# Will this change to a Trainium2 kernel pass its check?

The kernel runs 4 model parts in a row (lintf, samvit, mingru, tinystar) on the 8 cores of one Trainium2 chip. It is written with Tile and Bass and kept as a source tree under src/, which a build step joins into one file. The check builds it, runs it in the instruction-level simulator with the race detector on, and compares the outputs with a reference. The source before the change passes.

## The change

~~~diff
--- a/src/common/exchange.py
+++ b/src/common/exchange.py
@@ -5,7 +5,7 @@
 POOL = mybir.EngineType.Pool
 BUFFERS = {
     "state": ("lin_parts",),
-    "kv": ("sam_k", "sam_v"),
+    "window": ("sam_other",),
     "hidden_in": ("sam_hh",),
     "sums": ("sam_recv",),
     "normed": ("min_h",),
--- a/src/common/project.py
+++ b/src/common/project.py
@@ -1,11 +1,11 @@
 from src.common import mm, vectors
 from src.common.arena import bank
 from src.common.kit import P
-def project(k, s, b, w, x, kts, mts, n, bias, residual=None, ready=None, late=False):
-    out = bank(k, b, [P, mts, n])
-    mms = [vectors.bias_mm(k, out[:, m, :], bias, m, n) for m in range(mts)]
-    rest = [(out[:, m, :], *residual(m)) for m in range(mts)] if residual else []
-    product = list(mm.features(lambda m: out[:, m, :], w, x, range(kts), range(mts), ready))
+def project(k, s, b, w, x, kts, mts, n, bias, residual=None, ready=None, late=False, first=0):
+    out, ms = bank(k, b, [P, mts, n]), range(first, first + mts)
+    mms = [vectors.bias_mm(k, out[:, m - first, :], bias, m, n) for m in ms]
+    rest = [(out[:, m - first, :], *residual(m)) for m in ms] if residual else []
+    product = list(mm.features(lambda m: out[:, m - first, :], w, x, range(kts), ms, ready))
     return out, mm.chain(s.pe, mms + (product + rest if late else rest + product))
 def split_sum(k, s, tag, out, b, after):
     m = s.act.copy(k.t[f"{tag}_x2b"][:], out, after=after)
--- a/src/samvit/attention.py
+++ b/src/samvit/attention.py
@@ -9,7 +9,7 @@
     at = slice(PER * g, PER * g + PER)
     out = bank(k, plan.S[g], [P, PER, P])
     mms = [(out[:, i, :], k.t["sam_rev"][:], pb[:, PER * g + i]) for i in range(PER)]
-    mms += [(out[:, i, :], q[:, PER * g + i, :], keys[:, :, PER * g + i, :]) for i in range(PER)]
+    mms += [(out[:, i, :], q[:, PER * g + i, :], keys[:, PER * g + i, :]) for i in range(PER)]
     m = mm.chain(s.pe, mms)
     m = s.dve.tensor_reduce(mx[:, at], out, X, OP.max, negate=True, after=[m])
     for i in range(PER):
--- a/src/samvit/loads.py
+++ b/src/samvit/loads.py
@@ -1,6 +1,6 @@
 from src.common.stream import cols, rows
 def loads(ins):
-    for w in "kvq":
+    for w in "qkv":
         yield [("sam_w" + w, cols(ins["samvit_w_" + w]))]
     yield [("sam_wo", cols(ins["samvit_w_o"]))]
     for i in range(2):
--- a/src/samvit/plan.py
+++ b/src/samvit/plan.py
@@ -3,8 +3,7 @@
     ("const", "sam_rev", [P, P], BF),
     ("odd", "sam_pb", [P, 6, 2, 64], BF),
     ("odd", "sam_h", [P, 6, 64], BF),
-    ("recv", "sam_k", [P, 2, 6, 64], BF),
-    ("recv", "sam_v", [P, 768], BF),
+    ("recv", "sam_other", [P, 6, 64], BF),
     ("odd", "sam_q", [P, 6, P], BF),
     ("odd", "sam_mx", [P, 6], F32),
     ("odd", "sam_p", [P, 6, P], BF),
@@ -16,22 +15,25 @@
     ("odd", "sam_send", [P, 6, 64], BF, "sam_mix"),
     ("odd", "sam_x2", [P, 6, 64], F32),
     ("odd", "sam_a_c", [P, 4, 64], F32, "sam_x2"),
+    ("odd", "sam_all", [P, 6, P], BF, "sam_x2"),
     ("odd", "sam_x2b", [P, 6, 64], BF),
     ("odd", "sam_a_sq", [P, 4, 64], BF, "sam_x2b"),
     ("odd", "sam_sq", [P, 6, 64], BF),
+    ("odd", "sam_y", [P, 6, 64], BF),
+    ("odd", "sam_v", [P, 768], BF, "sam_sq"),
     ("odd", "sam_c", [P, 6, 64], F32),
     ("odd", "sam_a_t", [P, 6, 64], F32, "sam_c"),
     ("odd", "sam_own", [P, 6, 64], F32, "sam_c"),
+    ("odd", "sam_k", [P, 6, P], BF, "sam_c"),
     ("odd", "sam_rstd", [P, 64], F32),
     ("odd", "sam_a_rstd", [P, 64], F32, "sam_rstd"),
-    ("odd", "min_xt", [P, 4, 320], BF, "sam_x2"),
+    ("odd", "min_xt", [P, 4, 320], BF, "sam_p"),
     ("recv", "sam_hh", [P, 2, 6, 64], BF),
     ("recv", "sam_recv", [P, 6, 64], BF),
-    ("odd", "sam_y", [P, 6, 64], BF),
     ("odd", "sam_rows", [64, 768], BF, "sam_q"),
-    ("odd", "lin_rows0", [64, 512], BF, "sam_pt"),
+    ("odd", "lin_rows0", [64, 512], BF, "sam_rinv"),
 ]
-NORM_A, K, V, Q = (4, 5), 6, (7, 4), 5
+NORM_A, Q, K, V = (4, 5), 5, (6, 7), (4, 3)
 S, PT, DEN, MIX = (6, 7), (4, 5), 0, 1
 OUT, NORM_M = 2, (3, 0)
 MLP, ROWS = (4, 5, 6, 7, 1), 2
--- a/src/samvit/project_in.py
+++ b/src/samvit/project_in.py
@@ -5,21 +5,26 @@
 from src.samvit.config import EPS, FOLD, KT, N, SCALE, WIDTH
 def normed(k, s):
     y, h = k.t["lin_y1"], k.t["sam_h"]
-    norm.feature_norm(k, s, "sam_a", y[:], y[:], h, FOLD, WIDTH, EPS, "samvit_g_a", "samvit_b_a", plan.NORM_A, (None, None), idle=(3, 5, plan.K))
+    norm.feature_norm(k, s, "sam_a", y[:], y[:], h, FOLD, WIDTH, EPS, "samvit_g_a", "samvit_b_a", plan.NORM_A, (None, None), idle=(3, 5, plan.Q))
     s.holds(y, h, *(k.t["sam_a_" + n] for n in ("sq", "c", "t", "rstd")), k.t["ones"], k.t[EPS], k.t["cols_samvit"])
+def own_half(k, s):
+    s.pool.tensor_copy(k.t["sam_all"][:, :, 0:N], k.t["sam_h"][:])
+    s.holds(k.t["sam_h"], k.t["sam_all"])
 def keys_values(k, s):
-    h, k_all, v_all, wv = k.t["sam_h"], k.t["sam_k"], k.t["sam_v"], k.w["sam_wv"]
-    out, m = project.project(k, s, plan.K, mm.column_blocks([k.w["sam_wk"]], KT), lambda kt: h[:, kt, :], KT, KT, N, "samvit_b_k")
-    s.act.copy(k_all[:, 0], out, after=[m], last=[k.banks[plan.K]])
-    marks = []
+    h, keys, v, wv = k.t["sam_all"], k.t["sam_k"], k.t["sam_v"], k.w["sam_wv"]
+    ready = s.dve.tensor_copy(h[:, :, N:P], k.t["sam_other"][:])
+    for g in range(2):
+        at = slice(3 * g, 3 * g + 3)
+        w = mm.column_blocks([k.w["sam_wk"]], KT)
+        out, m = project.project(k, s, plan.K[g], w, lambda kt: h[:, kt, :], KT, 3, P, "samvit_b_k", ready=lambda kt: [ready], first=3 * g)
+        s.act.copy(keys[:, at, :], out, after=[m], last=[k.banks[plan.K[g]]])
     for g in range(2):
         b, at = plan.V[g], slice(g * 384, g * 384 + 384)
-        out = bank(k, b, [N, 384])
-        mms = [vectors.bias_row_mm(k, out[:, c * P : (c + 1) * P], "samvit_b_v", 3 * g + c, N) for c in range(3)]
+        out = bank(k, b, [P, 384])
+        mms = [vectors.bias_row_mm(k, out[:, c * P : (c + 1) * P], "samvit_b_v", 3 * g + c, P) for c in range(3)]
         m = mm.chain(s.pe, mms + [(out, h[:, kt, :], wv[:, kt, at]) for kt in range(KT)])
-        marks.append((s.dve.tensor_copy, s.act.copy)[g](v_all[0:N, at], out, after=[m]))
-    s.holds(h, k_all, v_all, k.t["ident"], k.t["vec_samvit"], k.slot_of["sam_wk"], k.slot_of["sam_wv"], *(k.banks[b] for b in plan.V))
-    return marks
+        (s.dve.tensor_copy, s.act.copy)[g](v[:, at], out, after=[m], last=[k.banks[b]])
+    s.holds(h, keys, v, k.t["sam_other"], k.t["ident"], k.t["vec_samvit"], k.slot_of["sam_wk"], k.slot_of["sam_wv"])
 def queries(k, s):
     h, q = k.t["sam_h"], k.t["sam_q"]
     out, m = project.project(k, s, plan.Q, mm.column_blocks([k.w["sam_wq"]], KT), lambda kt: h[:, kt, :], KT, KT, N, "samvit_b_q")
--- a/src/schedule.py
+++ b/src/schedule.py
@@ -87,17 +87,18 @@
 def samvit(k, take):
     with section(k, "sam_norm") as s:
         project_in.normed(k, s)
-    with section(k, "sam_kv") as s:
-        project_in.keys_values(k, s)
-    exchange.pair_swap(k, "kv", [(k.t["sam_k"][:, 1], k.t["sam_k"][:, 0]), (k.t["sam_v"][64:128, :], k.t["sam_v"][0:64, :])])
+    exchange.pair_swap(k, "window", [(k.t["sam_other"][:], k.t["sam_h"][:])])
     take(4)
     with section(k, "sam_q") as s:
+        project_in.own_half(k, s)
         project_in.queries(k, s)
         rows.to_rows(k, s, k.t["lin_y1"], k.t["lin_rows1"][:], lin_plan.REST[1]["rows"])
         s.holds(k.t["lin_rows1"], k.t["lin_y1"])
     outputs.send(k, "y0", 1)
     vectors.load(k, "tinystar", k.pool)
     first_half_mixed(k)
+    with section(k, "sam_kv") as s:
+        project_in.keys_values(k, s)
     with section(k, "sam_attention") as s:
         sam_second.attend(k, s, sam_attention.run(k, s))
     exchange.pair_swap(k, "hidden_in", [(k.t["sam_hh"][:, 1], k.t["sam_hh"][:, 0])])
~~~

## Review

The change replaces the key and value exchange with an exchange of sam_h. In which order do sections, exchanges and weight takes stand ahead of samvit in src/schedule.py?

~~~text
$ cat -n src/schedule.py | sed -n '1,80p'
1	from contextlib import ExitStack
2	from src import outputs, setup
3	from src.common import arena, consts, exchange, rows, tables, vectors
4	from src.common.kit import Kit
5	from src.common.ring import Ring
6	from src.common.section import section
7	from src.common.stream import Stream
8	from src.lintf import loads as lin_loads
9	from src.lintf import mix, norm_in, query, state
10	from src.lintf import plan as lin_plan
11	from src.lintf import second as lin_second
12	from src.mingru import gates, own, stats
13	from src.mingru import loads as min_loads
14	from src.mingru import plan as min_plan
15	from src.mingru import second as min_second
16	from src.samvit import attention as sam_attention
17	from src.samvit import bias as sam_bias
18	from src.samvit import loads as sam_loads
19	from src.samvit import plan as sam_plan
20	from src.samvit import project_in
21	from src.samvit import second as sam_second
22	from src.tinystar import attention as tin_attention
23	from src.tinystar import keys as tin_keys
24	from src.tinystar import loads as tin_loads
25	from src.tinystar import plan as tin_plan
26	from src.tinystar import queries
27	from src.tinystar import second as tin_second
28	SLOTS = 16
29	FLAT = "p a b -> p (a b)"
30	ORDER = [*range(16), 0, 6, 7, 8, 9, 10, 11, 12, 13, 1, 2]
31	PLANS = (consts.PLAN, vectors.PLAN, lin_plan.TENSORS, sam_plan.TENSORS, min_plan.TENSORS, tin_plan.TENSORS)
32	def run(tc, ins, outs):
33	    with ExitStack() as es:
34	        k = Kit(tc, ins, outs)
35	        es.enter_context(arena.placed(k, PLANS, SLOTS, min_plan.APART))
36	        k.gathers = outputs.gathers(k)
37	        es.enter_context(exchange.opened(k, k.gathers))
38	        es.enter_context(tc.manual_schedule())
39	        groups = [*lin_loads.loads(ins), *sam_loads.loads(ins), *min_loads.loads(ins), *tin_loads.loads(ins)]
40	        groups[16:16] = [tin_loads.past(ins, "k"), tin_loads.past(ins, "v")]
41	        take = Stream(k, groups, ORDER).take
42	        pid = setup.first(k, take)
43	        take(3)
44	        sam_bias.load(k, k.sp, pid)
45	        setup.zeros(k)
46	        lintf(k, take)
47	        samvit(k, take)
48	        mingru(k, take)
49	        tinystar(k, take)
50	def lintf(k, take):
51	    with section(k, "lin_in") as s:
52	        state.run(k, s, norm_in.run(k, s, norm_in.stats(k, s)))
53	    exchange.all_gather(k, "state", k.t["lin_parts"][:], k.t["lin_part"][:].rearrange(FLAT), "R p c -> S p R c")
54	    take(6, sent="lin_part")
55	    vectors.load(k, "samvit", k.pool)
56	    vectors.load(k, "mingru", k.pool)
57	    with section(k, "lin_q") as s:
58	        query.run(k, s)
59	    with section(k, "cols_lintf") as s:
60	        vectors.columns(k, s, "lintf", 2)
61	    with section(k, "lin_attend1") as s:
62	        x2 = lin_second.output(k, s, 1, mix.mixed(k, s, 1, mix.state(k, s)))
63	        ready = lin_second.normed(k, s, 1, *x2)
64	        tables.use(k, "gelu")
65	        ring = Ring(*lin_plan.REST[1]["ring"])
66	        lin_second.down(k, s, ring, 1, x2[0], lin_second.up(k, s, ring, ready))
67	    tables.use(k, "ln_exp")
68	    with section(k, "cols_samvit") as s:
69	        vectors.columns(k, s, "samvit", 3)
70	def first_half_mixed(k):
71	    with section(k, "lin_mixed0") as s:
72	        mix.mixed(k, s, 0)
73	def first_half_output(k):
74	    with section(k, "lin_output0") as s:
75	        lin_second.output(k, s, 0, None)
76	def first_half_norm(k):
77	    with section(k, "lin_norm0") as s:
78	        lin_second.normed(k, s, 0, None, None)
79	def first_half_mlp(k):
80	    with section(k, "lin_mlp0") as s:
~~~

src/common/arena.py is the file behind bank in the changed project.py. How are tiles and banks placed, and what does the alias name in a plan row do?

~~~text
$ cat -n src/common/arena.py | sed -n '1,58p'
1	from contextlib import contextmanager
2	from src.common.kit import BF, F32, P
3	PRIVATE = ("const", "recv", "keys")
4	SHARED = ("even", "odd")
5	SLOT = 4608
6	def size_of(shape, dtype):
7	    n = 4 if dtype == F32 else 2
8	    for s in shape[1:]:
9	        n *= s
10	    return (n + 31) // 32 * 32
11	def layout(plans, slots):
12	    end = {r: 0 for r in PRIVATE + SHARED}
13	    spots = {}
14	    for plan in plans:
15	        at = {r: end[r] if r in PRIVATE else 0 for r in end}
16	        for region, name, shape, dtype, *over in plan:
17	            assert name not in spots, name
18	            if over:
19	                spots[name] = spots[over[0]]
20	                continue
21	            spots[name] = (region, at[region])
22	            at[region] += size_of(shape, dtype)
23	        for r in end:
24	            end[r] = max(end[r], at[r])
25	    base, total = {}, slots * SLOT * 2
26	    for r in PRIVATE + SHARED:
27	        base[r], total = total, total + end[r]
28	    return {name: base[region] + at for name, (region, at) in spots.items()}, total
29	def check_apart(plans, spots, apart):
30	    size = {name: size_of(shape, dtype) for plan in plans for _, name, shape, dtype, *_ in plan}
31	    for ones, others in apart:
32	        for a in ones:
33	            for b in others:
34	                assert spots[a] + size[a] <= spots[b] or spots[b] + size[b] <= spots[a], (a, b)
35	@contextmanager
36	def placed(k, plans, slots, apart=()):
37	    nc = k.nc
38	    spots, total = layout(plans, slots)
39	    check_apart(plans, spots, apart)
40	    with nc.sbuf_tensor("arena", [P, total // 2], BF) as arena:
41	        base = nc.lookup_mloc(arena).addr
42	        for plan in plans:
43	            for _, name, shape, dtype, *_ in plan:
44	                k.t[name] = nc.alloc_sbuf_tensor_at(name, list(shape), dtype, offset=base + spots[name])
45	        k.slots = [nc.alloc_sbuf_tensor_at(f"slot{i}", [P, SLOT], BF, offset=base + i * SLOT * 2) for i in range(slots)]
46	        k.banks = [nc.alloc_psum_tensor(f"bank{i}", [P, 512], F32) for i in range(8)]
47	        yield
48	def bank(k, i, shape, dtype=F32, base=0):
49	    n = 1
50	    for s in shape[1:]:
51	        n *= s
52	    ap = k.banks[i][:, :]
53	    if dtype == BF:
54	        ap = ap.bitcast(BF)
55	    ap = ap[base : base + shape[0], 0:n]
56	    if len(shape) == 3:
57	        ap = ap.rearrange("p (a b) -> p a b", a=shape[1])
58	    return ap
~~~

The schedule imports src/common/section.py, the section object used by the changed functions. What does holds do, and how do sections order the engines?

~~~text
$ cat -n src/common/section.py | sed -n '1,40p'
1	from contextlib import contextmanager
2	NAMES = ("pe", "act", "dve", "pool")
3	class Lane:
4	    def __init__(self, name, engine, sem, done):
5	        self.engine, self.sem, self.done, self.n, self.passed = engine, sem, done, 0, {}
6	        self.serial = name == "pool"
7	    def wait(self, *marks):
8	        for lane, n in filter(None, marks):
9	            if self.passed.get(id(lane), 0) < n:
10	                self.engine.wait_ge(lane.sem, n)
11	                self.passed[id(lane)] = n
12	    def count(self, inst, last=()):
13	        inst.then_inc(self.sem, 1)
14	        self.n += 1
15	        if last:
16	            self.done.setdefault((self.sem, self.n), []).extend(t[:] for t in last)
17	        return self, self.n
18	    def __getattr__(self, name):
19	        call = getattr(self.engine, name)
20	        def counted(*args, after=(), last=(), **kw):
21	            self.wait(*after, (self, self.n) if self.serial else None)
22	            return self.count(call(*args, **kw), last)
23	        return counted
24	class Section:
25	    def __init__(self, k):
26	        self.done, self.held = {}, []
27	        self.lanes = [Lane(n, getattr(k, n), k.sems[n], self.done) for n in NAMES]
28	        self.pe, self.act, self.dve, self.pool = self.lanes
29	    def holds(self, *tensors):
30	        self.held += [t[:] for t in tensors]
31	    def close(self):
32	        for lane in self.lanes:
33	            if lane.n:
34	                self.done.setdefault((lane.sem, lane.n), []).extend(self.held)
35	@contextmanager
36	def section(k, name):
37	    s = Section(k)
38	    with k.tc.tile_critical(name=name, done=s.done):
39	        yield s
40	        s.close()
~~~

Section lanes were shown to wait on marks passed as after, and the Pool lane also on its own last count. The key and query products are built in project.py through mm.features. How does src/common/mm.py use ready, the block ranges and column_blocks?

~~~text
$ cat -n src/common/mm.py | sed -n '1,29p'
1	def chain(pe, mms, after=(), last=()):
2	    mms = list(mms)
3	    pe.wait(*after)
4	    for i, (out, lhsT, rhs, *marks) in enumerate(mms):
5	        if marks:
6	            pe.wait(*marks[0])
7	        inst = pe.engine.matmul(out, lhsT, rhs, start=i == 0, stop=i == len(mms) - 1)
8	    return pe.count(inst, last)
9	def idle(k, s, n, b, after=()):
10	    s.pe.wait(*after)
11	    ones, out = k.t["ones"], k.banks[b]
12	    for i in range(n):
13	        inst = s.pe.engine.matmul(out[:, :], ones[:], ones[:, 0:1].broadcast_to([128, 512]), start=True, stop=True)
14	    if n:
15	        s.pe.count(inst, [out])
16	        s.holds(ones)
17	def transposes(pe, pairs, ident, after=(), last=()):
18	    pe.wait(*after)
19	    for out, in_ in pairs:
20	        inst = pe.engine.transpose(out, in_, ident)
21	    return pe.count(inst, last)
22	def features(out, w, x, kts, mts, ready=None):
23	    for kt in kts:
24	        for i, m in enumerate(mts):
25	            yield (out(m), w(kt, m), x(kt), ready(kt)) if ready and i == 0 else (out(m), w(kt, m), x(kt))
26	def column_blocks(w, per):
27	    return lambda kt, m: w[m // per][:, kt, m % per * 128 : (m % per + 1) * 128]
28	def row_blocks(w, per):
29	    return lambda kt, m: w[kt // per][:, kt % per, m * 128 : (m + 1) * 128]
~~~

The change rewrites keys_values and adds own_half in src/samvit/project_in.py. What do the unchanged lines of that file, such as queries and its holds, read and write?

~~~text
$ cat -n src/samvit/project_in.py | sed -n '1,28p'
1	from src.common import mm, norm, project, vectors
2	from src.common.arena import bank
3	from src.common.kit import P
4	from src.samvit import plan
5	from src.samvit.config import EPS, FOLD, KT, N, SCALE, WIDTH
6	def normed(k, s):
7	    y, h = k.t["lin_y1"], k.t["sam_h"]
8	    norm.feature_norm(k, s, "sam_a", y[:], y[:], h, FOLD, WIDTH, EPS, "samvit_g_a", "samvit_b_a", plan.NORM_A, (None, None), idle=(3, 5, plan.K))
9	    s.holds(y, h, *(k.t["sam_a_" + n] for n in ("sq", "c", "t", "rstd")), k.t["ones"], k.t[EPS], k.t["cols_samvit"])
10	def keys_values(k, s):
11	    h, k_all, v_all, wv = k.t["sam_h"], k.t["sam_k"], k.t["sam_v"], k.w["sam_wv"]
12	    out, m = project.project(k, s, plan.K, mm.column_blocks([k.w["sam_wk"]], KT), lambda kt: h[:, kt, :], KT, KT, N, "samvit_b_k")
13	    s.act.copy(k_all[:, 0], out, after=[m], last=[k.banks[plan.K]])
14	    marks = []
15	    for g in range(2):
16	        b, at = plan.V[g], slice(g * 384, g * 384 + 384)
17	        out = bank(k, b, [N, 384])
18	        mms = [vectors.bias_row_mm(k, out[:, c * P : (c + 1) * P], "samvit_b_v", 3 * g + c, N) for c in range(3)]
19	        m = mm.chain(s.pe, mms + [(out, h[:, kt, :], wv[:, kt, at]) for kt in range(KT)])
20	        marks.append((s.dve.tensor_copy, s.act.copy)[g](v_all[0:N, at], out, after=[m]))
21	    s.holds(h, k_all, v_all, k.t["ident"], k.t["vec_samvit"], k.slot_of["sam_wk"], k.slot_of["sam_wv"], *(k.banks[b] for b in plan.V))
22	    return marks
23	def queries(k, s):
24	    h, q = k.t["sam_h"], k.t["sam_q"]
25	    out, m = project.project(k, s, plan.Q, mm.column_blocks([k.w["sam_wq"]], KT), lambda kt: h[:, kt, :], KT, KT, N, "samvit_b_q")
26	    s.dve.tensor_scalar_mul(q[0:64, :, 0:64], out[0:64], SCALE, after=[m])
27	    s.act.mul(q[64:128, :, 64:128], out[64:128], SCALE, after=[m])
28	    s.holds(h, q, k.t["ident"], k.t["vec_samvit"], k.slot_of["sam_wq"], k.banks[plan.Q])
~~~

The arena and the plan's rows gave placements: sam_all lies over sam_x2, sam_k over sam_c, sam_v over sam_sq and sam_y. The hazard here is shared bytes. Which engine writes and reads each tile in src/samvit/attention.py, and in what order?

~~~text
$ cat -n src/samvit/attention.py | sed -n '1,36p'
1	from src.common import mm, softmax
2	from src.common.arena import bank
3	from src.common.kit import ACT, BF, OP, P, X
4	from src.samvit import plan
5	from src.samvit.config import KT, N
6	PER = 3
7	def scores(k, s, g):
8	    q, keys, pb, mx, p = (k.t["sam_" + n] for n in ("q", "k", "pb", "mx", "p"))
9	    at = slice(PER * g, PER * g + PER)
10	    out = bank(k, plan.S[g], [P, PER, P])
11	    mms = [(out[:, i, :], k.t["sam_rev"][:], pb[:, PER * g + i]) for i in range(PER)]
12	    mms += [(out[:, i, :], q[:, PER * g + i, :], keys[:, :, PER * g + i, :]) for i in range(PER)]
13	    m = mm.chain(s.pe, mms)
14	    m = s.dve.tensor_reduce(mx[:, at], out, X, OP.max, negate=True, after=[m])
15	    for i in range(PER):
16	        j = PER * g + i
17	        m = s.act.activation(p[:, j, :], out[:, i, :], ACT.Exp, bias=mx[:, j : j + 1], after=[m], last=[k.banks[plan.S[g]]] if i == PER - 1 else ())
18	    return m
19	def flipped(k, s, g, ready, copy):
20	    p, pt = k.t["sam_p"], k.t["sam_pt"]
21	    at = slice(PER * g, PER * g + PER)
22	    tp = bank(k, plan.PT[g], [P, PER, P], BF)
23	    m = mm.transposes(s.pe, ((tp[:, i, :], p[:, PER * g + i, :]) for i in range(PER)), k.t["ident"][:], after=[ready])
24	    return copy(pt[:, at, :], tp, after=[m], last=[k.banks[plan.PT[g]]])
25	def run(k, s):
26	    pt, v, rinv, mix = k.t["sam_pt"], k.t["sam_v"], k.t["sam_rinv"], k.t["sam_mix"]
27	    ready = [scores(k, s, g) for g in range(2)]
28	    flat = [flipped(k, s, 0, ready[0], s.dve.tensor_copy), flipped(k, s, 1, ready[1], s.act.copy)]
29	    out = bank(k, plan.MIX, [P, KT, N])
30	    sums = lambda out: [[(out[a : a + 64], k.t["ones"][:, a : a + 64], pt[:, :, a : a + 64])] for a in (0, 64)]
31	    md = softmax.inverse_sums(k, s, plan.DEN, [P, KT, N], sums, rinv[:], flat)
32	    for a in (0, 64):
33	        m = mm.chain(s.pe, ((out[a : a + 64, i, :], v[:, 128 * i + a : 128 * i + a + 64], pt[:, i, a : a + 64]) for i in range(KT)))
34	    m = s.dve.tensor_tensor(mix[:], out, rinv[:], OP.mult, after=[m, md], last=[k.banks[plan.MIX]])
35	    s.holds(*(k.t["sam_" + n] for n in ("q", "k", "v", "pb", "mx", "p", "pt", "rinv", "rev")), k.t["ident"], k.t["ones"])
36	    return m
~~~

The plan puts sam_x2, sam_x2b, sam_sq, sam_c and sam_y near the new keys and values. Which lines of src/samvit/second.py write them, and after which marks?

~~~text
$ cat -n src/samvit/second.py | sed -n '1,32p'
1	from src.common import gelu, mm, norm, project
2	from src.common.kit import OP
3	from src.common.ring import Ring
4	from src.samvit import plan
5	from src.samvit.config import EPS, FOLD, HT, KT, N, WIDTH
6	def attend(k, s, mixed):
7	    y, mix, x2, x2b, hh = (k.t[n] for n in ("lin_y1", "sam_mix", "sam_x2", "sam_x2b", "sam_hh"))
8	    residual = lambda m: (k.t["ident"][:], y[:, FOLD[m], :])
9	    w = mm.column_blocks([k.w["sam_wo"]], KT)
10	    out, m = project.project(k, s, plan.OUT, w, lambda kt: mix[:, kt, :], KT, KT, N, "samvit_b_o", residual, ready=lambda kt: [mixed])
11	    xb, xf = project.split_sum(k, s, "sam", out, plan.OUT, [m])
12	    idle = (3, 4, plan.MLP[0])
13	    norm.feature_norm(k, s, "sam", x2[:], x2b[:], hh[:, 0], range(KT), WIDTH, EPS, "samvit_g_m", "samvit_b_m", plan.NORM_M, (xf, xb), idle)
14	    s.holds(y, mix, x2, x2b, hh, *(k.t["sam_" + n] for n in ("sq", "c", "t", "rstd")), k.slot_of["sam_wo"])
15	    s.holds(*(k.t[n] for n in ("ident", "ones", EPS, "vec_samvit", "cols_samvit")))
16	def mlp(k, s):
17	    hh, hid, x2, own, send = (k.t["sam_" + n] for n in ("hh", "hid", "x2", "own", "send"))
18	    up = mm.column_blocks([k.w["sam_up0"], k.w["sam_up1"]], 6)
19	    down = mm.row_blocks([k.w["sam_down0"], k.w["sam_down1"]], 6)
20	    ring = Ring(*plan.MLP)
21	    marks = gelu.up(k, s, ring, lambda kt: hh[:, :, kt, :], [None] * KT, up, KT, HT, 2 * N, "samvit_b_up", hid)
22	    for lo, b, out, m in gelu.down(k, s, ring, hid, marks, down, HT, KT, 2 * N, "samvit_b_down", bias_n=N, parts=2):
23	        at = slice(lo, lo + KT // 2)
24	        sent = s.act.copy(send[:, at, :], out[:, :, N : 2 * N], after=[m], last=[send])
25	        ring.free(b, s.dve.tensor_tensor(own[:, at, :], out[:, :, 0:N], x2[:, at, :], OP.add, after=[sent], last=[k.banks[b]]))
26	    s.holds(hh, hid, x2, own, k.t["ident"], k.t["vec_samvit"], *(k.slot_of[n] for n in ("sam_up0", "sam_up1", "sam_down0", "sam_down1")))
27	    return sent
28	def finish(k, s, first):
29	    y, own, recv = k.t["sam_y"], k.t["sam_own"], k.t["sam_recv"]
30	    marks = [s.dve.tensor_tensor(y[:, at, :], own[:, at, :], recv[:, at, :], OP.add) for at in (slice(0, first), slice(first, KT))]
31	    s.holds(y, own, recv)
32	    return marks[0]
~~~

The changed project_in.py calls norm.feature_norm with idle=(3, 5, plan.Q). What does src/common/norm.py do with these values and which sam_a tiles does it write?

~~~text
$ cat -n src/common/norm.py | sed -n '1,40p'
1	from src.common import mm, vectors
2	from src.common.arena import bank
3	from src.common.kit import ACT, OP, P
4	def spread(ap, n, m):
5	    return ap.unsqueeze(1).broadcast_to([P, n, m])
6	def inverse_root(k, s, out, var, scale, eps, after, last=()):
7	    m = s.act.activation(out, var, ACT.Ln, bias=k.t[eps][:], scale=scale, after=after, last=last)
8	    return s.act.activation(out, out, ACT.Exp, scale=-0.5, after=[m])
9	def reciprocal(k, s, out, in_, eps, after, last=()):
10	    m = s.act.activation(out, in_, ACT.Ln, bias=k.t[eps][:] if eps else 0.0, after=after, last=last)
11	    return s.act.activation(out, out, ACT.Exp, scale=-1.0, after=[m])
12	def affine(s, who, out, in_, g, b, after):
13	    if who == "act":
14	        return s.act.activation(out, in_, ACT.Identity, bias=b, scale=g, after=after)
15	    return s.dve.tensor_scalar(out, in_, g, b, OP.mult, OP.add, after=after)
16	def feature_norm(k, s, tag, x, xb, h, kts, width, eps, gain, shift, banks, after, idle=(0, 0, 0)):
17	    _, nd, n = x.shape
18	    nk = len(kts)
19	    sq, t, rstd = k.t[f"{tag}_sq"], k.t[f"{tag}_t"], k.t[f"{tag}_rstd"]
20	    src, m = x, after[0]
21	    if shift is not None:
22	        tot = bank(k, banks[0], [P, n])
23	        m = mm.chain(s.pe, ((tot, k.t["ones"][:], xb[:, kt, :]) for kt in kts), after=[after[1]])
24	        src = k.t[f"{tag}_c"][:]
25	        m = s.dve.scalar_tensor_tensor(src, spread(tot, nd, n), -1.0 / width, x, OP.mult, OP.add, after=[m, after[0]], last=[k.banks[banks[0]]])
26	        mm.idle(k, s, idle[0], banks[1])
27	    centred = m
28	    m = s.act.activation(sq[:], src, ACT.Square, after=[m])
29	    var = bank(k, banks[1], [P, n])
30	    m = mm.chain(s.pe, ((var, k.t["ones"][:], sq[:, kt, :]) for kt in kts), after=[m], last=[sq])
31	    mm.idle(k, s, idle[1], idle[2])
32	    for lo, hi in ((0, nd), (nd, nk)):
33	        if hi > lo:
34	            g = s.dve.tensor_tensor(t[:, lo:hi, :], src[:, kts[lo] : kts[lo] + hi - lo, :], vectors.spread(k, gain, lo, hi, n), OP.mult, after=[centred])
35	    m = inverse_root(k, s, rstd[:], var, 1.0 / width, eps, [m], last=[k.banks[banks[1]]])
36	    out = h if shift is None else t
37	    m = s.dve.tensor_tensor(out[:, 0:nk, :], t[:, 0:nk, :], spread(rstd[:], nk, n), OP.mult, after=[m, g])
38	    if shift is not None:
39	        m = s.dve.tensor_tensor(h[:, 0:nk, :], t[:, 0:nk, :], vectors.spread(k, shift, 0, nk, n), OP.add, after=[m])
40	    return [m] * nk
~~~

A new hazard: norm.py line 31 idles into bank plan.Q, 5, which equals NORM_A[1], where var lies. What do the docs say of race detection?

~~~text
$ grep -rnE '[Rr]ace (detector|detection|checker)|detect_race|PSUM.*race|race.*PSUM' docs
(library or docs, not printed)
~~~

Sections share lane semaphores and pass done to tile_critical. Which docs lines say how tile_critical with done waits at entry and reuses a semaphore?

~~~text
$ grep -rnE 'tile_critical|done=' docs
(library or docs, not printed)
~~~

The race grep pointed to 02-psum.md lines 189 and 206: the race detector raises when nothing orders the accesses of two engines to one bank and 32-partition quadrant, even on different bytes. What exactly does that page say of a matmul beside a reader of the bank?

~~~text
$ cat -n docs/trainium-docs/memories/02-psum.md | sed -n '180,210p'
(library or docs, not printed)
~~~

The critical-section grep pointed to 02-tile.md lines 118, 135 and 147: Tile puts no waits between the body's own instructions, and the values in done= count from entry, so sections may share a semaphore. What do lines 118 to 165 say of waits between instructions inside a body?

~~~text
$ cat -n docs/trainium-docs/programming-models/02-tile.md | sed -n '118,165p'
(library or docs, not printed)
~~~

The docs answered both questions: Tile adds no waits between instructions inside a body, and the detector reports unordered accesses by two engines to one PSUM bank and 32-partition quadrant. Lane counts start from each section's entry. What does the check report for bank 5 in sam_norm?

## Verdict

1. The change swaps sam_h before the projections, runs sam_kv later, moves tiles, and replaces idle bank plan.K (6) by plan.Q (5) in sam_norm.
2. Bytes: sam_all, sam_k and sam_v lie over sam_x2, sam_c, sam_sq and sam_y. Between sections their order is left to Tile; inside sam_attention the norm's writes follow PE marks issued after the reads of sam_k and sam_v. This item is closed; min_xt and lin_rows0 moved too and stay open at low weight.
3. Bank 5, the heaviest: norm.py line 29 puts var into NORM_A[1], bank 5. Line 31 then issues 5 idle matmuls into idle[2]. Before, that was bank 6. Now it is bank 5 itself. ACT reads var at line 35 after the mark of line 30, and the idle matmuls wait for no ACT mark. Tile adds no wait between the body's own instructions, so PE writes and the ACT read are unordered: a PSUM race.

Forecast: data race.

## The check

~~~text
tile_stack_lintf_samvit_mingru_tinystar.py: 50 modules, 1488 lines
E   concourse.bass_interp.WorkerRaceCondition: Worker process crashed during simulation: 1 (exit code 1), 2 (exit code 1), 3 (exit code 1), 4 (exit code 1), 5 (exit code 1), 6 (exit code 1), 7 (exit code 1), 8 (exit code 1)
E   Worker 1 raised bass_rust.PsumBankConflict: PSUM bank conflict (core 0): Activation READ(bank5) and the earlier PE WRITE(bank5) both use PSUM bank 5, partitions 0-31, and nothing orders them: the earlier instruction is PE instruction #296 and engine Activation is only synchronized with PE instructions through #295. Two engines may not access one 2048-byte PSUM bank within the same 32-partition quadrant at the same time, reads included and whether or not their bytes overlap (here partitions 0-127 on PE and 0-127 on Activation): the bank is one single-ported RAM per partition and the hardware does not arbitrate. On trn2 the NEFF runs to completion and NRT reports TRAINIUM_NC_ERROR_TYPE_PSUM_COLLISION (NRT_EXEC_COMPLETED_WITH_ERR, code 1004), a colliding read can return corrupted data and a colliding Activation or DVE write is mostly dropped; measured for every pairing of a PE write, an Activation read or write and a DVE read or write in one block, clean across quadrants and across banks. Order the two with a semaphore wait, or put them on different banks. (neuron-cc's scheduler fen
E   Prior Instruction I-874 :  PE Matmult out=[dt.float32@bank5_set:[[512, 128], [1, 512]]] in=[dt.bfloat16@timed_kernel/ones_96_set:[[128, 128], [0, 512]], dt.bfloat16@timed_kernel/ones_96_set:[[128, 128], [1, 128]]] start_tensor_calc=True stop_tensor_calc=True tile_size=(128, 128) tile_position=(0, 0)  layer=timed_kernel
E   Current Instruction I-883 : ACT Activation wait:S[lane_pe]>=25 out=[dt.float32@timed_kernel/sam_a_rstd_164_set:[[64, 128], [1, 64]]] in=[dt.float32@bank5_set:[[512, 128], [1, 64]], dt.float32@timed_kernel/eps6_99_set:[[1, 128], [1, 1]], 0.0013020833333333333, 0] func=ActivationFunctionType.Ln  update:S[lane_act]++1 layer=timed_kernel
E   Prior WRITE AP: PhysicalAccessPattern(ap=[[512, 128], [1, 512]], offset=0, dtype=dt.float32, dynamic_ap_info=None, memref='bank5', memsetref='bank5_set', shape_register=None, bass_ap=None)
E   Current READ AP: PhysicalAccessPattern(ap=[[512, 128], [1, 64]], offset=0, dtype=dt.float32, dynamic_ap_info=None, memref='bank5', memsetref='bank5_set', shape_register=None, bass_ap=None)
E   Prior Instruction Traceback:
E     File "test_sim_stack_lintf_samvit_mingru_tinystar.py", line 1161, in test_tile_stack_lintf_samvit_mingru_tinystar
E       _rtest()
E     File "test_sim_stack_lintf_samvit_mingru_tinystar.py", line 867, in test_tile_stack_lintf_samvit_mingru_tinystar
E       _ret = tile_stack_lintf_samvit_mingru_tinystar_kernel(tc, ins, outs)
E     File "src/main.py:6, in tile_stack_lintf_samvit_mingru_tinystar_kernel
E       schedule__run(tc, ins, outs)
E     File "src/schedule.py:47, in schedule__run
E       schedule__samvit(k, take)
E     File "src/schedule.py:89, in schedule__samvit
E       samvit_project_in__normed(k, s)
E     File "src/samvit/project_in.py:8, in samvit_project_in__normed
E       common_norm__feature_norm(k, s, "sam_a", y[:], y[:], h, samvit_config__FOLD, samvit_config__WIDTH, samvit_config__EPS, "samvit_g_a", "samvit_b_a", samvit_plan__NORM_A, (None, None), idle=(3, 5, samvit_plan__Q))
E     File "src/common/norm.py:31, in common_norm__feature_norm
E       common_mm__idle(k, s, idle[1], idle[2])
E     File "src/common/mm.py:13, in common_mm__idle
E       inst = s.pe.engine.matmul(out[:, :], ones[:], ones[:, 0:1].broadcast_to([128, 512]), start=True, stop=True)
E   Current Instruction Traceback:
E     File "test_sim_stack_lintf_samvit_mingru_tinystar.py", line 1161, in test_tile_stack_lintf_samvit_mingru_tinystar
E       _rtest()
E     File "test_sim_stack_lintf_samvit_mingru_tinystar.py", line 867, in test_tile_stack_lintf_samvit_mingru_tinystar
E       _ret = tile_stack_lintf_samvit_mingru_tinystar_kernel(tc, ins, outs)
E     File "src/main.py:6, in tile_stack_lintf_samvit_mingru_tinystar_kernel
E       schedule__run(tc, ins, outs)
E     File "src/schedule.py:47, in schedule__run
E       schedule__samvit(k, take)
E     File "src/schedule.py:89, in schedule__samvit
E       samvit_project_in__normed(k, s)
E     File "src/samvit/project_in.py:8, in samvit_project_in__normed
E       common_norm__feature_norm(k, s, "sam_a", y[:], y[:], h, samvit_config__FOLD, samvit_config__WIDTH, samvit_config__EPS, "samvit_g_a", "samvit_b_a", samvit_plan__NORM_A, (None, None), idle=(3, 5, samvit_plan__Q))
E     File "src/common/norm.py:35, in common_norm__feature_norm
E       m = common_norm__inverse_root(k, s, rstd[:], var, 1.0 / width, eps, [m], last=[k.banks[banks[1]]])
E     File "src/common/norm.py:7, in common_norm__inverse_root
E       m = s.act.activation(out, var, common_kit__ACT.Ln, bias=k.t[eps][:], scale=scale, after=after, last=last)
E     File "src/common/section.py:22, in counted
E       return self.count(call(*args, **kw), last)
E   (The other workers' errors are in this exception's `raised`, and on stderr.)
1 failed
~~~

## Finding the cause

The check answered: PsumBankConflict on bank 5, between the idle matmul of norm.py line 31 and the ACT read of line 35, set off by project_in.py line 8. How does that line stand now, so that the bank can be replaced?

~~~text
$ cat -n src/samvit/project_in.py | sed -n '1,33p'
1	from src.common import mm, norm, project, vectors
2	from src.common.arena import bank
3	from src.common.kit import P
4	from src.samvit import plan
5	from src.samvit.config import EPS, FOLD, KT, N, SCALE, WIDTH
6	def normed(k, s):
7	    y, h = k.t["lin_y1"], k.t["sam_h"]
8	    norm.feature_norm(k, s, "sam_a", y[:], y[:], h, FOLD, WIDTH, EPS, "samvit_g_a", "samvit_b_a", plan.NORM_A, (None, None), idle=(3, 5, plan.Q))
9	    s.holds(y, h, *(k.t["sam_a_" + n] for n in ("sq", "c", "t", "rstd")), k.t["ones"], k.t[EPS], k.t["cols_samvit"])
10	def own_half(k, s):
11	    s.pool.tensor_copy(k.t["sam_all"][:, :, 0:N], k.t["sam_h"][:])
12	    s.holds(k.t["sam_h"], k.t["sam_all"])
13	def keys_values(k, s):
14	    h, keys, v, wv = k.t["sam_all"], k.t["sam_k"], k.t["sam_v"], k.w["sam_wv"]
15	    ready = s.dve.tensor_copy(h[:, :, N:P], k.t["sam_other"][:])
16	    for g in range(2):
17	        at = slice(3 * g, 3 * g + 3)
18	        w = mm.column_blocks([k.w["sam_wk"]], KT)
19	        out, m = project.project(k, s, plan.K[g], w, lambda kt: h[:, kt, :], KT, 3, P, "samvit_b_k", ready=lambda kt: [ready], first=3 * g)
20	        s.act.copy(keys[:, at, :], out, after=[m], last=[k.banks[plan.K[g]]])
21	    for g in range(2):
22	        b, at = plan.V[g], slice(g * 384, g * 384 + 384)
23	        out = bank(k, b, [P, 384])
24	        mms = [vectors.bias_row_mm(k, out[:, c * P : (c + 1) * P], "samvit_b_v", 3 * g + c, P) for c in range(3)]
25	        m = mm.chain(s.pe, mms + [(out, h[:, kt, :], wv[:, kt, at]) for kt in range(KT)])
26	        (s.dve.tensor_copy, s.act.copy)[g](v[:, at], out, after=[m], last=[k.banks[b]])
27	    s.holds(h, keys, v, k.t["sam_other"], k.t["ident"], k.t["vec_samvit"], k.slot_of["sam_wk"], k.slot_of["sam_wv"])
28	def queries(k, s):
29	    h, q = k.t["sam_h"], k.t["sam_q"]
30	    out, m = project.project(k, s, plan.Q, mm.column_blocks([k.w["sam_wq"]], KT), lambda kt: h[:, kt, :], KT, KT, N, "samvit_b_q")
31	    s.dve.tensor_scalar_mul(q[0:64, :, 0:64], out[0:64], SCALE, after=[m])
32	    s.act.mul(q[64:128, :, 64:128], out[64:128], SCALE, after=[m])
33	    s.holds(h, q, k.t["ident"], k.t["vec_samvit"], k.slot_of["sam_wq"], k.banks[plan.Q])
~~~

The bank conflict is the reported fault, while the moved min_xt stayed open in the review. Which engines write and read min_xt in src/mingru/own.py, and does the section hold it?

~~~text
$ cat -n src/mingru/own.py | sed -n '1,8p'
1	from concourse.bass import ds
2	from src.mingru.config import FIRST, FROM, KT, LAST, N, T
3	def run(k, s):
4	    x, xt, own = k.t["min_x"], k.t["min_xt"], k.t["min_own"]
5	    m = s.pool.tensor_copy(xt[:].rearrange("p k (r c) -> p r k c", r=FROM), x[:, 0:FROM, :].rearrange("p r (k c) -> p r k c", k=KT))
6	    s.pool.tensor_copy(own[:, :, 0:FIRST], xt[:, :, ds(k.pid * FIRST, FIRST)], after=[m])
7	    s.pool.tensor_copy(own[:, :, FIRST:N], xt[:, :, ds(k.pid * LAST + (T - 8 * LAST), LAST)])
8	    s.holds(x, xt, own)
~~~

The idle matmuls are to go to a bank other than NORM_A[1]. Which lines of src/ still name plan.K, plan.Q, plan.V or NORM_A after the change?

~~~text
$ grep -rnE 'plan\.(K|Q|V)\b|NORM_A' src
src/tinystar/queries.py:8:    ready = norm.feature_norm(k, s, "tin_a", x, x, k.t["tin_h"], FOLD, WIDTH, EPS, "tinystar_g_a", "tinystar_b_a", plan.NORM_A, (None, None))
src/tinystar/queries.py:14:    out, m = project.project(k, s, plan.Q, w, lambda kt: h[:, kt, :], KT, KT, N, "tinystar_b_q", ready=lambda kt: [ready[kt]])
src/tinystar/queries.py:15:    mq = s.dve.tensor_scalar_mul(qs[:], out, SCALE, after=[m], last=[k.banks[plan.Q]])
src/tinystar/plan.py:39:NORM_A = (0, 1)
src/samvit/project_in.py:8:    norm.feature_norm(k, s, "sam_a", y[:], y[:], h, FOLD, WIDTH, EPS, "samvit_g_a", "samvit_b_a", plan.NORM_A, (None, None), idle=(3, 5, plan.Q))
src/samvit/project_in.py:19:        out, m = project.project(k, s, plan.K[g], w, lambda kt: h[:, kt, :], KT, 3, P, "samvit_b_k", ready=lambda kt: [ready], first=3 * g)
src/samvit/project_in.py:20:        s.act.copy(keys[:, at, :], out, after=[m], last=[k.banks[plan.K[g]]])
src/samvit/project_in.py:22:        b, at = plan.V[g], slice(g * 384, g * 384 + 384)
src/samvit/project_in.py:30:    out, m = project.project(k, s, plan.Q, mm.column_blocks([k.w["sam_wq"]], KT), lambda kt: h[:, kt, :], KT, KT, N, "samvit_b_q")
src/samvit/project_in.py:33:    s.holds(h, q, k.t["ident"], k.t["vec_samvit"], k.slot_of["sam_wq"], k.banks[plan.Q])
src/samvit/plan.py:36:NORM_A, Q, K, V = (4, 5), 5, (6, 7), (4, 3)
src/lintf/query.py:9:    out = bank(k, plan.Q, [P, KT, P])
src/lintf/query.py:16:    s.holds(h, q, k.t["lin_min"], k.t["vec_lintf"], k.t["ident"], k.slot_of["lin_wq"], k.banks[plan.Q])
src/lintf/norm_in.py:23:    mm.idle(k, s, 3, plan.K)
src/lintf/state.py:18:    kp, mms = by_rows(k, plan.K, k.w["lin_wk"], "lintf_b_k")
src/lintf/state.py:20:    vp, mms = by_rows(k, plan.V, k.w["lin_wv"], "lintf_b_v")
src/lintf/state.py:33:    s.holds(k.t["lin_h"], kk, v, part, tmp, k.t["vec_first"], k.t["ident"], k.slot_of["lin_wk"], *(k.banks[b] for b in (plan.K, plan.V, *plan.STATE)))
~~~

The listings showed project_in.py line 8 passing plan.Q as the third idle value, and plan.py line 36 setting NORM_A to (4, 5), Q to 5 and K to (6, 7). own.py holds min_xt and orders its first Pool pair by a mark. Does the kernel pass with plan.K[0] there?

The message names an ACT read of bank 5 and an earlier PE write of bank 5, with ACT synchronized with PE through instruction 295 and the write being instruction 296. In norm.py the chain of line 30 puts var into banks[1], which is 5 by NORM_A (4, 5) in plan.py line 36. Line 31 then issues idle[1], 5 matmuls, into idle[2]. The change made idle[2] plan.Q, also 5, in project_in.py line 8; it was plan.K, 6. The Ln of line 35 waits for the mark of line 30, so it is ordered behind the chain but not against the idle matmuls that follow on PE. These overwrite var while ACT may read it. K is now a pair, so plan.K[0] restores bank 6.

~~~diff
--- a/src/samvit/project_in.py
+++ b/src/samvit/project_in.py
@@ -5,7 +5,7 @@
 from src.samvit.config import EPS, FOLD, KT, N, SCALE, WIDTH
 def normed(k, s):
     y, h = k.t["lin_y1"], k.t["sam_h"]
-    norm.feature_norm(k, s, "sam_a", y[:], y[:], h, FOLD, WIDTH, EPS, "samvit_g_a", "samvit_b_a", plan.NORM_A, (None, None), idle=(3, 5, plan.Q))
+    norm.feature_norm(k, s, "sam_a", y[:], y[:], h, FOLD, WIDTH, EPS, "samvit_g_a", "samvit_b_a", plan.NORM_A, (None, None), idle=(3, 5, plan.K[0]))
     s.holds(y, h, *(k.t["sam_a_" + n] for n in ("sq", "c", "t", "rstd")), k.t["ones"], k.t[EPS], k.t["cols_samvit"])
 def own_half(k, s):
     s.pool.tensor_copy(k.t["sam_all"][:, :, 0:N], k.t["sam_h"][:])
~~~

The bank conflict in sam_norm should go away, because the idle matmuls write bank 6 and var stays in bank 5. The kernel likely passes with matching outputs; a remaining fault would likely come from the tiles that moved, such as min_xt or lin_rows0.

~~~text
tile_stack_lintf_samvit_mingru_tinystar.py: 50 modules, 1488 lines
Relative error of output 0 in the simulator: 2.576e-03
Relative error of output 1 in the simulator: 3.557e-03
Relative error of output 2 in the simulator: 4.698e-03
Relative error of output 3 in the simulator: 5.228e-03
1 passed
~~~

## Why

In src/common/norm.py the chain of line 30 writes var in banks[1], which for sam_norm is bank 5 by NORM_A (4, 5) in src/samvit/plan.py. Line 31 then issues five idle matmuls into idle[2]. The change set idle[2], in src/samvit/project_in.py line 8, to plan.Q, also 5, where plan.K, 6, had stood. The Ln called from line 35 waits on lane_pe for the chain, not for the matmuls behind it: PsumBankConflict names PE instruction 296 as the write, with Activation synchronized through 295. With plan.K[0], 6, as the one edit, the kernel passed.

To carry away: in sam_norm, idle matmuls issued between the var chain and its ACT read held in bank 6 and failed in var's own bank 5, where the read's wait on the chain did not cover them.

Read before the verdict: src/schedule.py:1-80, src/common/arena.py:1-58, src/common/section.py:1-40, src/common/mm.py:1-29, src/samvit/project_in.py:1-28, src/samvit/attention.py:1-36, src/samvit/second.py:1-32, src/common/norm.py:1-40, docs/trainium-docs/memories/02-psum.md:180-210, docs/trainium-docs/programming-models/02-tile.md:118-165.
